# Will this change to a Trainium2 kernel pass its check?

The kernel runs 3 model parts in a row (pythia1b, helium, granmoe) on the 8 cores of one Trainium2 chip. It is written with Tile and Bass and kept as a source tree under src/, which a build step joins into one file. The check builds it, runs it in the instruction-level simulator with the race detector on, and compares the outputs with a reference. The source before the change passes.

## The change

~~~diff
--- a/src/schedule.py
+++ b/src/schedule.py
@@ -73,20 +73,20 @@
         up.tiles(k, s, EARLY, (0, 1))
         wait(k.nc.vector, k.mark["hid", EARLY, 1])
         fold.tile_on_dve(k, s, LATE, 0)
-        up.tiles(k, s, EARLY, (2, 3))
+        up.tiles(k, s, EARLY, (2, 3, 4))
     k.x.gather_tiles(p.y[0][:], p.own[LATE][0][:])
     with Section(k) as s:
         fold.tile(k, s, LATE, 1)
     k.x.gather_tiles(p.y[1][:], p.own[LATE][1][:])
     with Section(k) as s:
-        up.tiles(k, s, EARLY, (4, 5))
-        wait(k.nc.sync, k.mark["hid", EARLY, 5])
+        up.tiles(k, s, EARLY, (5, 6))
+        wait(k.nc.sync, k.mark["hid", EARLY, 6])
         k.stream.run(s, helium_load.gate_up(k, 1))
-        up.tiles(k, s, EARLY, (6, 7))
+        up.tiles(k, s, EARLY, (7,))
         rows.turn(k, s, p.own[LATE], p.rows[LATE], (0, 1))
     rows.send(k, p.late_rows, p.rows[LATE])
     with Section(k) as s:
-        down.tiles(k, s, EARLY, EVEN[:3])
+        down.tiles(k, s, EARLY, EVEN[:5])
         k.nc.scalar.preload_act_table(ACT.Sqrt)
 def helium(k):
     with Section(k) as s:
@@ -106,7 +106,7 @@
         k.stream.run(s, granmoe_load.projections(k))
         k.stream.run(s, granmoe_load.cache(k, "v"))
     with Section(k) as s:
-        down.tiles(k, s, EARLY, EVEN[3:4])
+        down.tiles(k, s, EARLY, EVEN[5:6])
         helium_down.tiles(k, s, range(8))
     k.x.send(k.he.last_recv[:], k.he.last[:], repeat="R p d t -> S p R d t")
     with Section(k) as s:
@@ -116,7 +116,7 @@
 def granmoe(k):
     p, he = k.py, k.he
     with Section(k) as s:
-        down.tiles(k, s, EARLY, EVEN[4:])
+        down.tiles(k, s, EARLY, EVEN[6:])
     out = k.outs[0]
     rows.store(k, [ENG.SP], [(k.nc.sync, p.rows[LATE][:], out[192:384, 0:256]), (k.nc.sync, p.late_rows[:, :, 1:8], out[192:384, 256:])])
     with Section(k) as s:
~~~

## Review

The diff moves up tiles earlier, and slices EVEN as [:5], [5:6] and [6:] where the source has [:3], [3:4] and [4:]. Around the three hunks in src/schedule.py, which sections and sends surround the moved tiles?

~~~text
$ cat -n src/schedule.py | sed -n '45,124p'
45	        norm.emit(k, s)
46	    load.residual(k)
47	    project.emit(k)
48	    rotation.emit(k)
49	def attention_and_late_rows(k):
50	    p = k.py
51	    with Section(k) as s:
52	        k.stream.run(s, helium_load.gate_up(k, 0))
53	        scores.emit(k, s)
54	        up.tiles(k, s, LATE, (0, 1, 2))
55	        mix.turn(k, s, LATE)
56	        up.tiles(k, s, LATE, (3,))
57	        mix.values(k, s, LATE)
58	        up.tiles(k, s, LATE, (4,))
59	        mix.turn(k, s, EARLY)
60	        up.tiles(k, s, LATE, (5,))
61	        mix.values(k, s, EARLY)
62	        up.tiles(k, s, LATE, (6, 7))
63	        s.frees(k.mark["scores"], p.q, p.k)
64	    with Section(k) as s:
65	        tables.residual(k, s)
66	    for j, which in enumerate((EVEN, ODD)):
67	        with Section(k) as s:
68	            down.tiles(k, s, LATE, which)
69	        k.x.scatter_parts(p.recv[LATE][j][:], p.part[LATE][j][:])
70	def late_exchange(k):
71	    p = k.py
72	    with Section(k) as s:
73	        up.tiles(k, s, EARLY, (0, 1))
74	        wait(k.nc.vector, k.mark["hid", EARLY, 1])
75	        fold.tile_on_dve(k, s, LATE, 0)
76	        up.tiles(k, s, EARLY, (2, 3))
77	    k.x.gather_tiles(p.y[0][:], p.own[LATE][0][:])
78	    with Section(k) as s:
79	        fold.tile(k, s, LATE, 1)
80	    k.x.gather_tiles(p.y[1][:], p.own[LATE][1][:])
81	    with Section(k) as s:
82	        up.tiles(k, s, EARLY, (4, 5))
83	        wait(k.nc.sync, k.mark["hid", EARLY, 5])
84	        k.stream.run(s, helium_load.gate_up(k, 1))
85	        up.tiles(k, s, EARLY, (6, 7))
86	        rows.turn(k, s, p.own[LATE], p.rows[LATE], (0, 1))
87	    rows.send(k, p.late_rows, p.rows[LATE])
88	    with Section(k) as s:
89	        down.tiles(k, s, EARLY, EVEN[:3])
90	        k.nc.scalar.preload_act_table(ACT.Sqrt)
91	def helium(k):
92	    with Section(k) as s:
93	        gains = helium_norm.gains(k, s)
94	        total = helium_norm.squares(k, s)
95	        first = [gate.first_products(k, s, gains), *(gate.products(k, s, f) for f in (1, 2))]
96	        root = helium_norm.root(k, s, total)
97	        for f, made in enumerate(first):
98	            gate.finish(k, s, f, *made, root)
99	        gate.tiles(k, s, (3,), root)
100	    with Section(k) as s:
101	        gate.tiles(k, s, (4, 5, 6), root)
102	        keys.pad(k, s)
103	        k.stream.run(s, helium_load.down(k))
104	        k.stream.run(s, granmoe_load.output(k))
105	        k.stream.run(s, granmoe_load.cache(k, "k"))
106	        k.stream.run(s, granmoe_load.projections(k))
107	        k.stream.run(s, granmoe_load.cache(k, "v"))
108	    with Section(k) as s:
109	        down.tiles(k, s, EARLY, EVEN[3:4])
110	        helium_down.tiles(k, s, range(8))
111	    k.x.send(k.he.last_recv[:], k.he.last[:], repeat="R p d t -> S p R d t")
112	    with Section(k) as s:
113	        helium_down.tiles(k, s, range(8, 16))
114	        output.zeros(k, s)
115	    k.x.send(k.he.recv[:], k.he.part[:], rearrange="R p (S a) t -> S p R a t")
116	def granmoe(k):
117	    p, he = k.py, k.he
118	    with Section(k) as s:
119	        down.tiles(k, s, EARLY, EVEN[4:])
120	    out = k.outs[0]
121	    rows.store(k, [ENG.SP], [(k.nc.sync, p.rows[LATE][:], out[192:384, 0:256]), (k.nc.sync, p.late_rows[:, :, 1:8], out[192:384, 256:])])
122	    with Section(k) as s:
123	        keys.pairs(k, s, range(12))
124	        down.tiles(k, s, EARLY, ODD[:5])
~~~

The lines show where the hunks sit, but the value of EVEN was not shown; lines 89, 109 and 119 hand its slices to down.tiles, and [:5] with [5:6] and [6:] still cover it once. Which tiles, banks and waits does src/pythia1b/down.py use for each call?

~~~text
$ cat -n src/pythia1b/down.py | sed -n '1,60p'
1	from src.common import evacuate, matmul
2	from src.common.names import P
3	from src.pythia1b.config import FF_TILES, HALF, HEAD_TILES
4	def tile(k, s, half, d):
5	    nc, p = k.nc, k.py
6	    bank = k.banks.next(s)
7	    cols = slice(d * P, (d + 1) * P)
8	    pairs = [(p.w_o[:, m, cols], p.mix[half][:, m, :]) for m in range(HEAD_TILES)]
9	    pairs += [(p.w_down[f // 2][:, f % 2, cols], p.hid[half][f][:]) for f in range(FF_TILES)]
10	    done = matmul.group(k, bank, bank.f[:, 0:HALF], pairs)
11	    engine = nc.scalar if d // 2 % 2 else nc.vector
12	    there = evacuate.copy(k, engine, bank, done, p.part[half][d % 2][:, d // 2, :], bank.f[:, 0:HALF])
13	    s.frees(there, p.part[half][d % 2])
14	    k.mark["down"] = there
15	    return done
16	def tiles(k, s, half, which):
17	    p = k.py
18	    for d in which:
19	        done = tile(k, s, half, d)
20	    s.frees(done, p.w_o, *p.w_down, p.mix[half], *p.hid[half])
~~~

Lines 73 to 85 of src/schedule.py call up.tiles with the moved indices. Which PSUM, SBUF tiles, engines and marks does src/pythia1b/up.py use, and what does the mark named hid stand for?

~~~text
$ cat -n src/pythia1b/up.py | sed -n '1,60p'
1	from src.common.names import ACT, P
2	from src.common.order import wait
3	from src.common import matmul
4	from src.pythia1b.config import HALF, K, columns
5	def tile(k, s, half, f):
6	    nc, p = k.nc, k.py
7	    bank = k.banks.next(s)
8	    pairs = [(p.w_up[c // 4][:, c % 4, f * P:(f + 1) * P], p.hm[:, c, columns(half)]) for c in range(K)]
9	    done = matmul.group(k, bank, bank.f[:, 0:HALF], pairs)
10	    wait(nc.scalar, done)
11	    bank.free = k.act.up(nc.scalar.activation(out=p.hid[half][f][:], in_=bank.f[:, 0:HALF], func=ACT.Gelu_apprx_tanh, bias=k.col("pythia1b_b_up", f), scale=1.0))
12	    k.mark["hid", half, f] = bank.free
13	    s.frees(bank.free, p.hid[half][f])
14	    s.frees(done, p.hm, *p.w_up)
15	def tiles(k, s, half, which):
16	    for f in which:
17	        tile(k, s, half, f)
~~~

down.py and up.py take a bank by k.banks.next(s), and each up tile sets bank.free and the mark hid from k.act.up. Line 2 of up.py imports wait from src/common/order.py. How do wait, Section, frees and the bank pool order reuse there?

~~~text
$ cat -n src/common/order.py | sed -n '1,80p'
1	class Count:
2	    def __init__(self, tc, name):
3	        self.name, self.sem = name, tc.alloc_semaphore(name)
4	        self.n = 0
5	        self.entry = 0
6	        self.seen = {}
7	    def up(self, inst, after=None, by=1):
8	        if after is not None and after[1] > after[0].entry:
9	            inst.wait_op(after[0].sem, after[1] - after[0].entry, "sem-ge")
10	        inst.then_inc(self.sem, by)
11	        self.n += by
12	        return self, self.n
13	def wait(engine, *marks):
14	    for mark in marks:
15	        if mark is None:
16	            continue
17	        count, value = mark
18	        if value > count.entry and value > count.seen.get(engine, 0):
19	            engine.wait_ge(count.sem, value - count.entry)
20	            count.seen[engine] = value
21	class Section:
22	    def __init__(self, k):
23	        self.k, self.done, self.last, self.constants = k, {}, {}, {}
24	    def __enter__(self):
25	        for count in self.k.counts:
26	            count.entry = count.n
27	            count.seen = {}
28	        self.guard = self.k.tc.tile_critical(done=self.done)
29	        self.guard.__enter__()
30	        self.banks = {}
31	        self.k.section = self
32	        return self
33	    def frees(self, mark, *tensors):
34	        count, value = mark
35	        assert value > count.entry, "a mark from before this section"
36	        for t in tensors:
37	            before = self.last.get((t.name, count.name))
38	            self.last[t.name, count.name] = (count, max(value, before[1] if before else 0), t)
39	    def __exit__(self, *exc):
40	        if exc[0] is None:
41	            for bank in self.banks.values():
42	                if bank.free is not None and bank.free[1] > bank.free[0].entry:
43	                    self.frees(bank.free, bank.tensor)
44	            for count, value, t in self.last.values():
45	                self.done.setdefault((count.sem, value - count.entry), []).append(t[:])
46	            for count in self.k.counts:
47	                if count.n > count.entry:
48	                    self.done.setdefault((count.sem, count.n - count.entry), [])
49	            if self.done:
50	                self.done[next(iter(self.done))].extend(t[:] for t in self.constants.values())
51	            self.k.section = None
52	        return self.guard.__exit__(*exc)
~~~

order.py lines 24 to 52 show that a section's done takes the tensors given to frees, its freed banks, the last counts and the constants; inside it, these files order the engines by explicit waits. down.py and up.py take hid, part, mix and w_up from k.py, the p of src/pythia1b. Where does src/pythia1b/plan.py place those tiles?

~~~text
$ cat -n src/pythia1b/plan.py | sed -n '1,75p'
1	from src.common.names import BF, F32, P
2	from src.pythia1b.config import FF_TILES, HALF, K, Q, ROWS
3	class Plan:
4	    def __init__(self, k):
5	        a = k.arena.place
6	        self.w_k = a("early", 0, "w_k", [P, K, 256], BF, (0, 2))
7	        self.w_q = a("early", 8192, "w_q", [P, K, 256], BF, (0, 2))
8	        self.w_v = a("early", 16384, "w_v", [P, K, 256], BF, (0, 2))
9	        self.x = [a("early", 24576 + 4096 * i, f"x{i}", [P, 2048], BF, (0, 1)) for i in range(3)]
10	        self.xt = a("early", 36864, "xt", [P, K, ROWS], BF, (1, 2))
11	        self.ha = a("early", 49152, "ha", [P, K, ROWS], BF, (1, 2))
12	        self.hm = a("hm", 0, "hm", [P, K, ROWS], BF, (1, 6))
13	        self.w_o = a("mlp", 0, "w_o", [P, 2, 2048], BF, (0, 10))
14	        self.w_up = [a("mlp", 8192 * (1 + i), f"w_up{i}", [P, 4, 1024], BF, (0, 6)) for i in range(4)]
15	        self.w_down = [a("mlp", 8192 * (5 + i), f"w_down{i}", [P, 2, 2048], BF, (0, 10)) for i in range(4)]
16	        self.stats = a("att", 5376, "stats", [P, 3, 4, 6], F32, (1, 1))
17	        self.mv = a("att", 5664, "mv", [P, 3, 5], F32, (1, 1))
18	        self.soft = a("const", 1536, "soft", [Q, 4, 4], F32, (3, 4))
19	        self.bias = a("const", 1600, "bias_od", [P, 2], F32, (0, 11))
20	        self.xc = a("att", 2304, "xc", [P, 3, 256], BF, (1, 6))
21	        self.angles = [a("att", 1536 + 384 * i, f"angles{i}", [P, 3, 64], BF, (0, 1)) for i in range(2)]
22	        self.xct = a("att", 0, "xct", [P, 2, ROWS], BF, (0, 11))
23	        self.cos = a("att", 3840, "cos", [64, ROWS], BF, (0, 2))
24	        self.sin = a("att", 4608, "sin", [64, ROWS], BF, (0, 2))
25	        self.k = a("att", 5376, "k", [P, 2, ROWS], BF, (2, 4))
26	        self.q = a("att", 6912, "q", [P, 2, ROWS], BF, (2, 4))
27	        self.v = a("att", 8448, "v", [P, 3, 256], BF, (2, 4))
28	        self.turn = a("att", 9984, "turn", [64, 2, ROWS], F32, (2, 2))
29	        self.p = [a("att", 9984 + 768 * i, f"p{i}", [Q, ROWS], BF, (3, 4)) for i in range(4)]
30	        self.pt = [a("att", 3840, "pt_early", [P, 2, HALF], BF, (4, 4)), a("att", 13056, "pt_late", [P, 3, HALF], BF, (4, 4))]
31	        self.mix = [a("att", 1536, "mix_early", [P, 2, HALF], BF, (4, 10)), a("att", 4608, "mix_late", [P, 2, HALF], BF, (4, 5))]
32	        self.hid = [[a("hid", 3072 * (1 - h) + 384 * f, f"hid{h}{f}", [P, HALF], BF, (4, 5) if h else (6, 10)) for f in range(FF_TILES)] for h in range(2)]
33	        self.part = [[a("part", 3072 * j, f"part{h}{j}", [P, 8, HALF], BF, (5, 6) if h else (7, 11)) for j in range(2)] for h in range(2)]
34	        self.recv = [None, [a("late", 3072 * j, f"recv1{j}", [P, 8, HALF], BF, (0, 6)) for j in range(2)]]
35	        self.recv[0] = [a(*at, f"recv0{j}", [P, 8, HALF], BF, life) for j, (at, life) in enumerate(((("att", 2304), (7, 11)), (("early", 8192), (10, 11))))]
36	        self.y = [a("late", 6144 + 3072 * j, f"y{j}", [P, 8, HALF], BF, (0, 10)) for j in range(2)]
37	        self.own = [[a("small", 6144 + 768 * (1 - h) + 384 * j, f"own{h}{j}", [P, HALF], BF, (5, 11)) for j in range(2)] for h in range(2)]
38	        self.acc = a("small", 9472, "acc", [P, HALF], F32, (6, 6))
39	        self.rows = [a("early", 49152, "rows0", [Q, 2, 8, 256], BF, (10, 11)), a("small", 8448, "rows1", [Q, 2, 1, 256], BF, (6, 11))]
40	        self.late_rows = k.nc.dram_tensor("late_rows", [Q, 2, 8, 256], BF)
~~~

plan.py lines 32 to 33 put hid00 to hid07 in the region hid from 3072 up, life 6 to 10, and part00 in part at 0 over part10. Hazards to settle: banks in rotation, hid marks pacing the gate_up loads, reuse of part bytes, empty EVEN slices. Where are these names set?

~~~text
$ grep -rnE 'EVEN\b|ODD\b|def gate_up|class Banks|def next|banks\.|mark\["(hid|down)"|def tile_on_dve|def place|def group|def copy|def run\(|"mlp"|"hid"|"part"|FF_TILES =' src
src/schedule.py:14:EVEN, ODD = range(0, 16, 2), range(1, 16, 2)
src/schedule.py:15:def run(tc, ins, outs):
src/schedule.py:66:    for j, which in enumerate((EVEN, ODD)):
src/schedule.py:74:        wait(k.nc.vector, k.mark["hid", EARLY, 1])
src/schedule.py:83:        wait(k.nc.sync, k.mark["hid", EARLY, 5])
src/schedule.py:89:        down.tiles(k, s, EARLY, EVEN[:3])
src/schedule.py:109:        down.tiles(k, s, EARLY, EVEN[3:4])
src/schedule.py:119:        down.tiles(k, s, EARLY, EVEN[4:])
src/schedule.py:124:        down.tiles(k, s, EARLY, ODD[:5])
src/schedule.py:128:        down.tiles(k, s, EARLY, ODD[5:6])
src/schedule.py:132:        down.tiles(k, s, EARLY, ODD[6:7])
src/schedule.py:137:        down.tiles(k, s, EARLY, ODD[7:8])
src/common/evacuate.py:3:def copy(k, engine, bank, ready, out, in_):
src/common/warm.py:4:    bank = k.banks.next(s)
src/common/arena.py:7:    "mlp": 73728,
src/common/arena.py:11:    "hid": 6144,
src/common/arena.py:12:    "part": 12288,
src/common/arena.py:28:    def place(self, region, at, name, shape, dtype, phases):
src/common/banks.py:8:class Banks:
src/common/banks.py:12:    def next(self, section):
src/common/stream.py:22:    def run(self, s, loads):
src/common/order.py:41:            for bank in self.banks.values():
src/common/setup.py:4:def place(k):
src/common/rows.py:6:    bank = k.banks.next(s)
src/common/vectors.py:13:        self.rows = place("part" if self.quad else "const", 0 if self.quad else at, "rows_" + set_name, shape, BF, (0, 1))
src/common/vectors.py:25:        bank = k.banks.next(s)
src/common/matmul.py:2:def group(k, bank, out, pairs, *marks):
src/pythia1b/down.py:6:    bank = k.banks.next(s)
src/pythia1b/down.py:14:    k.mark["down"] = there
src/pythia1b/mix.py:7:    bank = k.banks.next(s)
src/pythia1b/mix.py:26:        bank = k.banks.next(s)
src/pythia1b/norm.py:25:    bank = k.banks.next(s)
src/pythia1b/config.py:6:HEAD_TILES, FF_TILES = 2, 8
src/pythia1b/tables.py:7:        bank = k.banks.next(s)
src/pythia1b/tables.py:17:        bank = k.banks.next(s)
src/pythia1b/project.py:14:    bank = k.banks.next(s)
src/pythia1b/project.py:30:    bank = k.banks.next(s)
src/pythia1b/plan.py:13:        self.w_o = a("mlp", 0, "w_o", [P, 2, 2048], BF, (0, 10))
src/pythia1b/plan.py:14:        self.w_up = [a("mlp", 8192 * (1 + i), f"w_up{i}", [P, 4, 1024], BF, (0, 6)) for i in range(4)]
src/pythia1b/plan.py:15:        self.w_down = [a("mlp", 8192 * (5 + i), f"w_down{i}", [P, 2, 2048], BF, (0, 10)) for i in range(4)]
(76 lines in all)
~~~

Line 14 of src/schedule.py makes EVEN range(0, 16, 2), so the three slices hold five, one and two indices and cover all eight: the slice hazard is closed. Banks.next is at src/common/banks.py line 12. How many banks rotate, and how is one released within and across sections?

~~~text
$ cat -n src/common/banks.py | sed -n '1,50p'
1	from src.common.names import BF, F32, P
2	class Bank:
3	    def __init__(self, nc, i):
4	        self.tensor = nc.alloc_psum_tensor(f"bank{i}", [P, 512], F32)
5	        self.f = self.tensor[:]
6	        self.b = self.tensor[:].bitcast(BF)
7	        self.free = None
8	class Banks:
9	    def __init__(self, nc):
10	        self.ring = [Bank(nc, i) for i in range(8)]
11	        self.turn = 0
12	    def next(self, section):
13	        bank = self.ring[self.turn % 8]
14	        self.turn += 1
15	        section.banks[bank.tensor.name] = bank
16	        return bank
17	    def plain(self):
18	        bank = self.ring[self.turn % 8]
19	        self.turn += 1
20	        return bank
~~~

banks.py lines 10 to 16 rotate eight banks and next issues no wait itself. down.py line 10 and up.py line 9 call group, defined at src/common/matmul.py line 2. Does group wait for bank.free, and for its operands such as hid?

~~~text
$ cat -n src/common/matmul.py | sed -n '1,40p'
1	from src.common.order import wait
2	def group(k, bank, out, pairs, *marks):
3	    nc = k.nc
4	    wait(nc.tensor, bank.free, *marks)
5	    last = len(pairs) - 1
6	    for i, (left, right) in enumerate(pairs):
7	        inst = nc.tensor.matmul(out, lhsT=left, rhs=right, start=i == 0, stop=i == last)
8	    return k.pe.up(inst)
~~~

matmul.py line 4 waits on PE for bank.free and named marks; a bank freed in an earlier section passes through order.py lines 41 to 43, and hid through up.py line 13. Which lines read the marks hid and down, take plain banks, or place tiles over hid, part, mlp or hm?

~~~text
$ grep -rnE 'mark\["(hid|down)"|mark\.get|\.plain\(|["'"'"'](mlp|hid|part|hm)["'"'"'], ?[0-9a-z]|class Section|p\.(hid|hm|part)\b' src
src/schedule.py:69:        k.x.scatter_parts(p.recv[LATE][j][:], p.part[LATE][j][:])
src/schedule.py:74:        wait(k.nc.vector, k.mark["hid", EARLY, 1])
src/schedule.py:83:        wait(k.nc.sync, k.mark["hid", EARLY, 5])
src/schedule.py:133:    k.x.scatter_parts(p.recv[EARLY][0][:], p.part[EARLY][0][:])
src/schedule.py:138:    k.x.scatter_parts(p.recv[EARLY][1][:], p.part[EARLY][1][:])
src/common/order.py:21:class Section:
src/pythia1b/down.py:9:    pairs += [(p.w_down[f // 2][:, f % 2, cols], p.hid[half][f][:]) for f in range(FF_TILES)]
src/pythia1b/down.py:12:    there = evacuate.copy(k, engine, bank, done, p.part[half][d % 2][:, d // 2, :], bank.f[:, 0:HALF])
src/pythia1b/down.py:13:    s.frees(there, p.part[half][d % 2])
src/pythia1b/down.py:14:    k.mark["down"] = there
src/pythia1b/down.py:20:    s.frees(done, p.w_o, *p.w_down, p.mix[half], *p.hid[half])
src/pythia1b/project.py:41:            hm = affine(k, p.hm, "pythia1b_g_m", "pythia1b_b_m", c)
src/pythia1b/project.py:55:        s.frees(hm, p.xt, p.hm)
src/pythia1b/plan.py:12:        self.hm = a("hm", 0, "hm", [P, K, ROWS], BF, (1, 6))
src/pythia1b/plan.py:13:        self.w_o = a("mlp", 0, "w_o", [P, 2, 2048], BF, (0, 10))
src/pythia1b/plan.py:14:        self.w_up = [a("mlp", 8192 * (1 + i), f"w_up{i}", [P, 4, 1024], BF, (0, 6)) for i in range(4)]
src/pythia1b/plan.py:15:        self.w_down = [a("mlp", 8192 * (5 + i), f"w_down{i}", [P, 2, 2048], BF, (0, 10)) for i in range(4)]
src/pythia1b/plan.py:32:        self.hid = [[a("hid", 3072 * (1 - h) + 384 * f, f"hid{h}{f}", [P, HALF], BF, (4, 5) if h else (6, 10)) for f in range(FF_TILES)] for h in range(2)]
src/pythia1b/plan.py:33:        self.part = [[a("part", 3072 * j, f"part{h}{j}", [P, 8, HALF], BF, (5, 6) if h else (7, 11)) for j in range(2)] for h in range(2)]
src/pythia1b/up.py:8:    pairs = [(p.w_up[c // 4][:, c % 4, f * P:(f + 1) * P], p.hm[:, c, columns(half)]) for c in range(K)]
src/pythia1b/up.py:11:    bank.free = k.act.up(nc.scalar.activation(out=p.hid[half][f][:], in_=bank.f[:, 0:HALF], func=ACT.Gelu_apprx_tanh, bias=k.col("pythia1b_b_up", f), scale=1.0))
src/pythia1b/up.py:12:    k.mark["hid", half, f] = bank.free
src/pythia1b/up.py:13:    s.frees(bank.free, p.hid[half][f])
src/pythia1b/up.py:14:    s.frees(done, p.hm, *p.w_up)
src/pythia1b/rotary.py:9:    wait(nc.vector, there, k.mark.get("turned"))
src/granmoe/plan.py:9:        self.sel = a("hid", 0, "g_sel", [P, 2, P], BF, (0, 2))
src/granmoe/plan.py:10:        self.swp = a("hid", 512, "g_swp", [P, 2, P], BF, (0, 2))
src/granmoe/plan.py:11:        self.angles = a("hid", 1024, "g_angles", [P, 2, 32], BF, (0, 2))
src/granmoe/plan.py:12:        self.w_o = a("mlp", 36864, "g_w_o", [P, 2, 1024], BF, (8, 10))
src/granmoe/plan.py:13:        self.keys = [a("hm", 3072 * j, f"g_keys{j}", [P, 24, 64], BF, (8, 9)) for j in range(3)]
src/helium/down.py:7:    pairs = [(p.w_down[f // 2][0:n, f % 2, d * P:(d + 1) * P], p.hid[f][0:n]) for f, n in enumerate(FF)]
src/helium/down.py:12:        there = evacuate.copy(k, nc.vector, bank, first, p.part[:, d, :], bank.f[:, 0:ROWS])
src/helium/down.py:14:        there = evacuate.copy(k, nc.scalar if d % 2 else nc.vector, bank, done, p.part[:, d, :], bank.f[:, 0:ROWS])
src/helium/down.py:15:    s.frees(there, p.part)
src/helium/down.py:21:    s.frees(done, *p.w_down, *p.hid)
src/helium/gate.py:33:    wait(nc.vector, done, root, k.mark.get(("g", f % 2)))
src/helium/gate.py:39:    there = k.dve.up(nc.vector.tensor_tensor(out=p.hid[f][0:n], in0=g[0:n], in1=u[0:n], op=ALU.mult))
src/helium/gate.py:41:    s.frees(there, p.hid[f], g, u, p.root)
src/helium/plan.py:8:        self.w_down = [a("mlp", 8192 * (1 + i), f"h_w_down{i}", [P, 2, 2048], BF, (8, 9)) for i in range(3)]
src/helium/plan.py:9:        self.w_down.append(a("mlp", 32768, "h_w_down3", [P, 1, 2048], BF, (8, 9)))
(44 lines in all)
~~~

Lines 74 and 83 of src/schedule.py are the listed readers of the mark hid; no listed placement puts another phase 6 to 10 tile on hid bytes 3072 up, though four matches of 44 stayed unprinted. The hid 6 wait now precedes helium_load.gate_up(k, 1): where do that load's destinations lie in src/helium?

~~~text
$ grep -rnE 'gate_up|w_gate|w_up|a\("|banks\.|queue|def (tiles|first_products|products)' src/helium
src/helium/down.py:6:    bank = k.banks.next(s)
src/helium/down.py:17:def tiles(k, s, which):
src/helium/norm.py:30:    bank = k.banks.next(s)
src/helium/gate.py:9:def products(k, s, f):
src/helium/gate.py:11:    bank = k.banks.next(s)
src/helium/gate.py:14:    for w, out in zip((p.w_gate, p.w_up), outs):
src/helium/gate.py:18:    s.frees(done, p.w_gate[f // 4], p.w_up[f // 4], *p.h)
src/helium/gate.py:20:def first_products(k, s, gains):
src/helium/gate.py:22:    banks = [k.banks.next(s) for _ in range(2)]
src/helium/gate.py:27:        for w, out in zip((p.w_gate, p.w_up), outs):
src/helium/gate.py:43:def tiles(k, s, which, root):
src/helium/plan.py:6:        self.w_gate = [a("early", at, f"w_gate{i}", [P, K, PARTS[i][1]], BF, (3, 8)) for i, at in enumerate((0, 32768))]
src/helium/plan.py:7:        self.w_up = [a("early", at, f"h_w_up{i}", [P, K, PARTS[i][1]], BF, (3, 8)) for i, at in enumerate((16384, 44544))]
src/helium/plan.py:8:        self.w_down = [a("mlp", 8192 * (1 + i), f"h_w_down{i}", [P, 2, 2048], BF, (8, 9)) for i in range(3)]
src/helium/plan.py:9:        self.w_down.append(a("mlp", 32768, "h_w_down3", [P, 1, 2048], BF, (8, 9)))
src/helium/plan.py:10:        self.g = [a("early", 56320 + 768 * i, f"g{i}", [P, ROWS], F32, (8, 8)) for i in range(2)]
src/helium/plan.py:11:        self.u = [a("early", 57856 + 768 * i, f"u{i}", [P, ROWS], F32, (8, 8)) for i in range(2)]
src/helium/plan.py:12:        self.root = a("early", 59392, "root", [P, ROWS], F32, (8, 8))
src/helium/plan.py:13:        self.sq = [a("hm", 9216 + 1536 * i, f"sq{i}", [P, 4, ROWS], BF, (8, 8)) for i in range(2)]
src/helium/plan.py:14:        self.acc = a("small", 9472, "h_acc", [P, 2, ROWS], F32, (8, 8))
src/helium/plan.py:15:        self.sums = a("small", 11008, "h_sums", [P, ROWS], BF, (8, 8))
src/helium/plan.py:16:        self.h = [a("part", 6144 + 3072 * j, f"h{j}", [P, 8, ROWS], BF, (8, 8)) for j in range(2)]
src/helium/plan.py:17:        self.hid = [a("hid", 384 * f, f"h_hid{f}", [P, ROWS], BF, (8, 9)) for f in range(len(FF))]
src/helium/plan.py:18:        self.part = a("part", 6144, "h_part", [P, 16, ROWS], BF, (9, 10))
src/helium/plan.py:19:        self.recv = a("late", 0, "h_recv", [P, 8, 2, ROWS], BF, (9, 11))
src/helium/plan.py:20:        self.last = a("small", 11520, "last_part", [P, 8, 24], BF, (9, 10))
src/helium/plan.py:21:        self.last_recv = a("small", 0, "last_recv", [P, 8, 8, 24], BF, (0, 10))
src/helium/plan.py:22:        self.own = [a("small", 7680 + 384 * j, f"h_own{j}", [P, ROWS], BF, (10, 11)) for j in range(2)]
src/helium/plan.py:23:        self.rows = a("early", 40960, "h_rows", [96, 2, 8, 256], BF, (10, 11))
src/helium/fold.py:6:    bank = k.banks.next(s)
src/helium/load.py:3:def tiles(ap):
src/helium/load.py:5:def gate_up(k, part):
src/helium/load.py:8:    for t, name in ((k.he.w_gate[part], "helium_w_gate"), (k.he.w_up[part], "helium_w_up")):
~~~

helium/plan.py lines 6 to 7 place gate_up part 1 at early 32768 and 44544, outside the mlp, hm and hid bytes of up; lines 16 to 17 keep h and h_hid off part00 and hid00 to hid07. The diff puts up beside fold.tile_on_dve: which tiles, engines and counts does fold touch?

~~~text
$ grep -rnE 'p\.(acc|own|recv|y)\b|def tile|recv\[|own\[|\.(act|dve|pool|pe)\.up\(' src/pythia1b
src/pythia1b/down.py:4:def tile(k, s, half, d):
src/pythia1b/down.py:9:    pairs += [(p.w_down[f // 2][:, f % 2, cols], p.hid[half][f][:]) for f in range(FF_TILES)]
src/pythia1b/down.py:16:def tiles(k, s, half, which):
src/pythia1b/norm.py:6:    k.mark["stats"] = k.dve.up(k.nc.vector.bn_stats(out=k.py.stats[:, i, c, :], in_=k.py.x[i][:, 512 * c:512 * c + 512]))
src/pythia1b/norm.py:9:    m = k.dve.up(nc.vector.bn_aggr(out=p.mv[:, i, 0:2], in_=p.stats[:, i]), after=k.mark["stats"])
src/pythia1b/norm.py:11:    return k.act.up(nc.scalar.activation(out=p.mv[:, i, 2:3], in_=p.mv[:, i, 1:2], func=ACT.Sqrt, bias=k.use(k.eps)[:, 1:2], scale=1.0))
src/pythia1b/norm.py:15:    m = k.dve.up(nc.vector.reciprocal(out=p.mv[:, i, 3:4], in_=p.mv[:, i, 2:3]))
src/pythia1b/norm.py:18:    return k.dve.up(nc.vector.scalar_tensor_tensor(out=p.mv[:, i, 4:5], in0=p.mv[:, i, 0:1], scalar=-1.0, in1=p.mv[:, i, 3:4], op0=ALU.mult, op1=ALU.mult), after=m)
src/pythia1b/norm.py:22:    return k.act.up(nc.scalar.activation(out=p.x[i][:], in_=p.x[i][:], func=ACT.Identity, bias=p.mv[:, i, 4:5], scale=p.mv[:, i, 3:4]))
src/pythia1b/norm.py:35:    return k.dve.up(nc.vector.tensor_scalar(out=half, in0=half, scalar1=p.mv[:, i, 0:1], scalar2=p.mv[:, i, 3:4], op0=ALU.subtract, op1=ALU.mult), after=m)
src/pythia1b/tables.py:23:        there = k.dve.up(nc.vector.tensor_tensor(out=p.bias[:, j:j + 1], in0=k.col("pythia1b_b_o", j), in1=k.col("pythia1b_b_down", j), op=ALU.add))
src/pythia1b/project.py:9:        return k.act.up(engine.activation(out=out[:, c, :], in_=p.xt[:, c, :], func=ACT.Identity, bias=k.col(bias, c), scale=k.col(gain, c)))
src/pythia1b/project.py:10:    return k.dve.up(nc.vector.tensor_scalar(out=out[:, c, :], in0=p.xt[:, c, :], scalar1=k.col(gain, c), scalar2=k.col(bias, c), op0=ALU.mult, op1=ALU.add))
src/pythia1b/project.py:19:    return bank, k.pe.up(inst)
src/pythia1b/plan.py:35:        self.recv[0] = [a(*at, f"recv0{j}", [P, 8, HALF], BF, life) for j, (at, life) in enumerate(((("att", 2304), (7, 11)), (("early", 8192), (10, 11))))]
src/pythia1b/fold.py:4:def tile_on_dve(k, s, half, j):
src/pythia1b/fold.py:6:    recv, out = p.recv[half][j], p.own[half][j]
src/pythia1b/fold.py:7:    done = fold.parts_on_dve(k, s, p.acc, [recv[:, r, :] for r in range(8)])
src/pythia1b/fold.py:8:    there = k.dve.up(nc.vector.scalar_tensor_tensor(out=out[:], in0=p.acc[:], scalar=p.bias[:, j:j + 1], in1=p.xct[:, j, columns(half)], op0=ALU.add, op1=ALU.add))
src/pythia1b/fold.py:10:    s.frees(there, out, p.acc, p.bias, p.xct)
src/pythia1b/fold.py:11:def tile(k, s, half, j):
src/pythia1b/fold.py:14:    recv, out = p.recv[half][j], p.own[half][j]
src/pythia1b/fold.py:15:    done = fold.parts(k, bank, bank.f[:, 0:HALF], [recv[:, r, :] for r in range(8)])
src/pythia1b/up.py:5:def tile(k, s, half, f):
src/pythia1b/up.py:11:    bank.free = k.act.up(nc.scalar.activation(out=p.hid[half][f][:], in_=bank.f[:, 0:HALF], func=ACT.Gelu_apprx_tanh, bias=k.col("pythia1b_b_up", f), scale=1.0))
src/pythia1b/up.py:15:def tiles(k, s, half, which):
src/pythia1b/scores.py:5:def tile(k, s, i):
src/pythia1b/scores.py:13:    done = k.pe.up(nc.tensor.matmul(bank.f[0:Q, i * Q:keys], lhsT=k.use(k.ident)[0:Q, 0:Q], rhs=k.mask[:, 0:keys - i * Q], start=False, stop=True, skip_group_check=True))
src/pythia1b/rotary.py:10:    a = k.dve.up(nc.vector.tensor_tensor(out=p.turn[:, 0, :], in0=t[0:64, 0, :], in1=p.cos[:], op=ALU.mult))
src/pythia1b/rotary.py:12:    bank.free = k.dve.up(nc.vector.tensor_tensor(out=p.turn[:, 1, :], in0=bank.f[0:64, 0:ROWS], in1=p.sin[:], op=ALU.mult))
src/pythia1b/rotary.py:13:    k.mark["turned"] = k.dve.up(nc.vector.tensor_tensor(out=t[0:64, 0, :], in0=p.turn[:, 0, :], in1=p.turn[:, 1, :], op=ALU.add), after=bank.free)
~~~

pythia1b/fold.py lines 6 to 10 have tile_on_dve use recv, acc, own, bias and xct with the k.dve count, and line 15 has tile fold into a bank; the printed lines of that file do not name hid. Still open is the release of banks and part00 by down.py line 12: does src/common/evacuate.py wait on the group, set bank.free and count each engine apart?

~~~text
$ cat -n src/common/evacuate.py | sed -n '1,30p'
1	from src.common.names import ACT, ALU
2	from src.common.order import wait
3	def copy(k, engine, bank, ready, out, in_):
4	    wait(engine, ready)
5	    if engine is k.nc.scalar:
6	        bank.free = k.act.up(engine.copy(out=out, in_=in_))
7	    else:
8	        bank.free = k.dve.up(engine.tensor_copy(out=out, in_=in_))
9	    return bank.free
10	def add_column(k, engine, bank, ready, out, in_, column):
11	    wait(engine, ready)
12	    if engine is k.nc.scalar:
13	        bank.free = k.act.up(engine.activation(out=out, in_=in_, func=ACT.Identity, bias=column, scale=1.0))
14	    else:
15	        bank.free = k.dve.up(engine.tensor_scalar_add(out, in_, column))
16	    return bank.free
17	def add_tensor(k, bank, ready, out, in_, other, column=None):
18	    nc = k.nc
19	    wait(nc.vector, ready)
20	    if column is None:
21	        inst = nc.vector.tensor_tensor(out=out, in0=in_, in1=other, op=ALU.add)
22	    else:
23	        inst = nc.vector.scalar_tensor_tensor(out=out, in0=in_, scalar=column, in1=other, op0=ALU.add, op1=ALU.add)
24	    bank.free = k.dve.up(inst)
25	    return bank.free
26	def add_then_scale(k, bank, ready, out, in_, column, factor):
27	    wait(k.nc.vector, ready)
28	    bank.free = k.dve.up(k.nc.vector.tensor_scalar(out=out, in0=in_, scalar1=column, scalar2=factor, op0=ALU.add, op1=ALU.mult))
29	    return bank.free
~~~

evacuate.py lines 4 to 9 wait for the group, set bank.free, and count scalar copies on k.act and vector copies on k.dve. The banks, hid marks, EVEN slices and gate_up placement are closed by read lines; Tile's ordering of part00 after part10's scatter was not read and stays open. Does the changed kernel pass?

## Verdict

1. The change moves EARLY up tile 4 before the first gather_tiles and tile 6 before gate_up(k, 1), moves the SP wait from hid 5 to hid 6, and computes two more EVEN down tiles before helium.
2. Slices: schedule.py:14 gives EVEN eight entries; [:5], [5:6], [6:] cover each once, and none is empty for down.py:20.
3. Banks: banks.py:10-16 rotates eight. matmul.py:4 waits for bank.free inside a section; order.py:41-43 hands frees to Tile between sections. Five down tiles cannot wrap; evacuate.py:4-9 sets bank.free.
4. Marks: hid 6 is made in the section that waits for it, so order.py:18 does not skip the wait for being from before entry. up.py:11-12 uses k.act on the scalar engine. No work behind the SP wait was seen to feed tile 6, so a deadlock is unlikely.
5. Memory: plan.py:32 holds hid00 to hid07 from hid 3072; h_hid (helium/plan.py:17) starts at 0. gate_up part 1 lies in early (helium/plan.py:6-7), apart from w_up and hm. fold.py:6-10 in pythia1b names no hid.
6. Weightiest: part00 shares bytes with part10 (plan.py:33), which scatter_parts reads at schedule.py:69. The new down tiles write more of part00 in a section that already wrote it. The Tile code ordering this was not read, so it stays open; likely the same section-level dependency covers it. down.py:13 frees part00 on both counts. Passing is likely.

Forecast: passes.

## The check

~~~text
tile_stack_pythia1b_helium_granmoe.py: 49 modules, 1378 lines
Relative error of output 0 in the simulator: 4.121e-03
Relative error of output 1 in the simulator: 4.896e-03
Relative error of output 2 in the simulator: 4.998e-03
1 passed
~~~

## What the pass rests on

The check passed with one test and errors below 5e-03, so the open part00 order did not fail. The five down tiles at schedule.py line 89 read hid without a mark, resting on up.py line 13. What does tile_critical do with a tensor that its done map omits?

~~~text
$ grep -rnE 'tile_critical|critical.*done|done:' lib/concourse
(library or docs, not printed)
~~~

The grep pointed to lib/concourse/tile_rust.pyi, lines 849 to 854, where tile_critical takes done as a map from semaphore and value to tensors, but its treatment of an omitted tensor was not shown. What does the description after line 849 say of such a tensor?

~~~text
$ cat -n lib/concourse/tile_rust.pyi | sed -n '845,920p'
(library or docs, not printed)
~~~

Those stub lines give the signature of tile_critical and no rule for an omitted tensor. Section in src/common/order.py passes done at line 28, and line 48 adds the last value of each raised count in k.counts, with an empty list where done lacks that key. Do the docs state what done= requires or waits for?

~~~text
$ grep -rnE 'done=|done map|tile_critical.*(release|wait|list)' docs
(library or docs, not printed)
~~~

The docs grep pointed to docs/trainium-docs/programming-models/02-tile.md, lines 140 to 160; it says that a tile listed at two or more values counts as done once every one of them has been reached, and omission has a rule at line 160. What exactly does each omitted access wait for?

~~~text
$ cat -n docs/trainium-docs/programming-models/02-tile.md | sed -n '134,164p'
(library or docs, not printed)
~~~

Lines 147 to 160 of 02-tile.md answer this: code after the section that relies on what the body did with a tile in done waits until the value listed for it, whereas a tensor missing from done, if the body writes it or it is hand-placed, holds back a later access until everything before that access is complete. The body writes hid at up.py line 11, so dropping line 13 would likely add order. Does rows.turn, between up tile 7 and down, make PE wait for ACT?

~~~text
$ cat -n src/common/rows.py | sed -n '1,35p'
1	from src.common import evacuate, transpose
2	from src.common.names import P
3	Q = 96
4	def turn(k, s, own, rows, which, *marks):
5	    nc, n = k.nc, len(which)
6	    bank = k.banks.next(s)
7	    pairs = [(bank.b[0:Q, P * (n * t + i):P * (n * t + i + 1)], own[j][:, Q * t:Q * (t + 1)]) for t in range(2) for i, j in enumerate(which)]
8	    done = transpose.into(k, bank, pairs, P, *marks)
9	    out = rows[:, :, 0, P * which[0]:P * (which[-1] + 1)]
10	    there = evacuate.copy(k, nc.vector, bank, done, out, bank.b[0:Q, 0:2 * P * n].rearrange("p (t f) -> p t f", t=2))
11	    s.frees(done, *(own[j] for j in which))
12	    s.frees(there, rows)
13	def send(k, dst, src, cols=slice(0, 256)):
14	    k.x.send_home(dst[:, :, :, :], lambda r: [(dst[:, t, r, cols], src[:, t, 0, cols]) for t in range(2)])
15	def store(k, engines, stores):
16	    for _ in k.x.at_home(*engines):
17	        for queue, rows, out in stores:
18	            queue.dma_start(out=out.rearrange("(t p) n -> p t n", p=Q), in_=rows.rearrange("p t r f -> p t (r f)"))
~~~

rows.py lines 6 to 12 show one bank and a DVE copy, so those lines add no PE wait for ACT, though the waits inside transpose.into were not read. The test finishes hid07 at the count of hid06. Does PE in the down section then race with the Gelu writing hid07?

The change leaves EARLY up tile 7 last and lets five down tiles follow. down.py line 10 reads hid07 on PE without a mark; order comes from up.py line 13, whose k.act count reaches Tile through done in order.py lines 44 to 45. Giving hid07 the earlier count of hid06 lets PE start on hid07 with no wait for its Gelu. Banks likely add none: the down section draws banks other than the one of tile 7. The race detector should report PE against ACT on hid07.

~~~diff
--- a/src/pythia1b/up.py
+++ b/src/pythia1b/up.py
@@ -10,7 +10,7 @@
     wait(nc.scalar, done)
     bank.free = k.act.up(nc.scalar.activation(out=p.hid[half][f][:], in_=bank.f[:, 0:HALF], func=ACT.Gelu_apprx_tanh, bias=k.col("pythia1b_b_up", f), scale=1.0))
     k.mark["hid", half, f] = bank.free
-    s.frees(bank.free, p.hid[half][f])
+    s.frees(k.mark["hid", half, f - 1] if (half, f) == (0, 7) else bank.free, p.hid[half][f])
     s.frees(done, p.hm, *p.w_up)
 def tiles(k, s, half, which):
     for f in which:
~~~

The build should succeed and the run should fail with a data race: a RaceCondition between the ACT write of hid07 and a PE matmul read of hid07 in the first EARLY down tile.

~~~text
tile_stack_pythia1b_helium_granmoe.py: 49 modules, 1378 lines
E   concourse.bass_interp.WorkerRaceCondition: Worker process crashed during simulation: 1 (exit code 1), 2 (exit code 1), 3 (exit code 1), 4 (exit code 1), 5 (exit code 1), 6 (exit code 1), 7 (exit code 1), 8 (exit code 1)
E   Worker 1 raised bass_rust.RaceCondition: Single-core race (core 0)
E   READ(timed_kernel/hid07_150) without proper synchronization with prior op WRITE(timed_kernel/hid07_150) which is Activation instruction #58, but this READ is only synchronized with Activation instructions through #57.
E   Prior Instruction I-1492 : ACT Activation wait:S[pe]>=67 out=[dt.bfloat16@timed_kernel/hid07_150_set:[[192, 128], [1, 192]]] in=[dt.float32@bank2_set:[[512, 128], [1, 192]], dt.float32@timed_kernel/cols_b_102_set+13:[[42, 128], [1, 1]], 1, 0] func=ActivationFunctionType.Gelu_apprx_tanh  update:S[act]++1 layer=timed_kernel
E   Current Instruction I-1761 :  PE Matmult wait:S[pe]>=68 out=[dt.float32@bank4_set:[[512, 128], [1, 192]]] in=[dt.bfloat16@timed_kernel/hid07_150_set:[[192, 128], [1, 192]], dt.bfloat16@timed_kernel/w_down3_120_set+2048:[[4096, 128], [1, 128]]] start_tensor_calc=False stop_tensor_calc=True tile_size=(128, 128) tile_position=(0, 0)  update:S[pe]++1 layer=timed_kernel
E   Prior WRITE AP: PhysicalAccessPattern(ap=[[192, 128], [1, 192]], offset=0, dtype=dt.bfloat16, dynamic_ap_info=None, memref='timed_kernel/hid07_150', memsetref='timed_kernel/hid07_150_set', shape_register=None, bass_ap=None)
E   Current READ AP: PhysicalAccessPattern(ap=[[192, 128], [1, 192]], offset=0, dtype=dt.bfloat16, dynamic_ap_info=None, memref='timed_kernel/hid07_150', memsetref='timed_kernel/hid07_150_set', shape_register=None, bass_ap=None)
E   Shadow view of prior WRITE:1030
E   Shadow view of current READ:1030
E   Prior Instruction Traceback:
E     File "test_sim_stack_pythia1b_helium_granmoe.py", line 1161, in test_tile_stack_pythia1b_helium_granmoe
E       _rtest()
E     File "test_sim_stack_pythia1b_helium_granmoe.py", line 867, in test_tile_stack_pythia1b_helium_granmoe
E       _ret = tile_stack_pythia1b_helium_granmoe_kernel(tc, ins, outs)
E     File "src/main.py:15, in tile_stack_pythia1b_helium_granmoe_kernel
E       schedule__run(tc, ins, outs)
E     File "src/schedule.py:25, in schedule__run
E       schedule__late_exchange(k)
E     File "src/schedule.py:85, in schedule__late_exchange
E       pythia1b_up__tiles(k, s, pythia1b_config__EARLY, (7,))
E     File "src/pythia1b/up.py:17, in pythia1b_up__tiles
E       pythia1b_up__tile(k, s, half, f)
E     File "src/pythia1b/up.py:11, in pythia1b_up__tile
E       bank.free = k.act.up(nc.scalar.activation(out=p.hid[half][f][:], in_=bank.f[:, 0:pythia1b_config__HALF], func=common_names__ACT.Gelu_apprx_tanh, bias=k.col("pythia1b_b_up", f), scale=1.0))
E   Current Instruction Traceback:
E     File "test_sim_stack_pythia1b_helium_granmoe.py", line 1161, in test_tile_stack_pythia1b_helium_granmoe
E       _rtest()
E     File "test_sim_stack_pythia1b_helium_granmoe.py", line 867, in test_tile_stack_pythia1b_helium_granmoe
E       _ret = tile_stack_pythia1b_helium_granmoe_kernel(tc, ins, outs)
E     File "src/main.py:15, in tile_stack_pythia1b_helium_granmoe_kernel
E       schedule__run(tc, ins, outs)
E     File "src/schedule.py:25, in schedule__run
E       schedule__late_exchange(k)
E     File "src/schedule.py:89, in schedule__late_exchange
E       pythia1b_down__tiles(k, s, pythia1b_config__EARLY, schedule__EVEN[:5])
E     File "src/pythia1b/down.py:19, in pythia1b_down__tiles
E       done = pythia1b_down__tile(k, s, half, d)
E     File "src/pythia1b/down.py:10, in pythia1b_down__tile
E       done = common_matmul__group(k, bank, bank.f[:, 0:pythia1b_config__HALF], pairs)
E     File "src/common/matmul.py:7, in common_matmul__group
E       inst = nc.tensor.matmul(out, lhsT=left, rhs=right, start=i == 0, stop=i == last)
E   caused by RuntimeError: in instruction I-1761: OpDebugInfo(OpDebugInfoData { op_name: None, tensorizer_id: None, filename: Some("tile_stack_pythia1b_helium_granmoe.py"), lineno: Some(562), bass_funcname: Some("common_matmul__group"), kernel_name: Some("test_tile_stack_pythia1b_helium_granmoe:timed_kernel"), 
E   (The other workers' errors are in this exception's `raised`, and on stderr.)
1 failed
~~~

## Why

Up tile 7 writes hid07 on ACT in one Section; a later one reads it on PE in the down tiles of EVEN[:5], for which down.py line 10 passes no mark. up.py line 13 lists hid07 at its own Gelu's count, which order.py lines 44 to 45 put into done, and that version passed. By 02-tile.md, later code that relies on how a section's body used a tile listed in done= waits for the listed value. With hid06's count listed for hid07, the run failed with RaceCondition: the PE read was synchronized with Activation through #57, the write being #58. The runs do not isolate the moved SP wait or part00's order after part10's scatter. In these runs hid07 listed at its own Gelu's count held, and listed one Activation earlier it raced with the down matmul.

Read before the verdict: src/schedule.py:45-124, src/pythia1b/down.py:1-60, src/pythia1b/up.py:1-60, src/common/order.py:1-80, src/pythia1b/plan.py:1-75, src/common/banks.py:1-50, src/common/matmul.py:1-40, src/common/evacuate.py:1-30.
